# Will this change to a Trainium2 kernel pass its check?

The kernel runs 4 model parts in a row (lintf, samvit, mingru, tinystar) on the 8 cores of one Trainium2 chip. It is written with Tile and Bass and kept as a source tree under src/, which a build step joins into one file. The check builds it, runs it in the instruction-level simulator with the race detector on, and compares the outputs with a reference. The source before the change passes.

## The change

~~~diff
--- a/src/common/arena.py
+++ b/src/common/arena.py
@@ -7,7 +7,7 @@
     "w2": 61440,
     "w3": 11264,
     "w4": 27648,
-    "recv": 17664,
+    "recv": 16704,
     "act": 22528,
 }
 START = {}
--- a/src/common/exchange.py
+++ b/src/common/exchange.py
@@ -5,13 +5,13 @@
 CORES_PER_NODE = 128
 TO_FIRST = 4 * 16 + 4 * 8
 class Sent:
-    def __init__(self, here, there):
-        self.here, self.there = here, there
+    def __init__(self, here, there, ready):
+        self.here, self.there, self.ready = here, there, ready
 def _semaphores(p, name):
     return [p.tc.alloc_semaphore(f"{name}_{end}", fresh=True) for end in ("in", "out")]
-def _track(p, arrived, n, dst, sent, m, src):
+def _track(p, arrived, n, dst, sent, m, src, ready):
     p.foreign += [(arrived, n, dst), (sent, m, src)]
-    return Sent(Mark(sent, m), Mark(arrived, n))
+    return Sent(Mark(sent, m), Mark(arrived, n), flat(ready))
 def flat(marks):
     if isinstance(marks, (list, tuple)):
         return [m for part in marks for m in flat(part)]
@@ -25,7 +25,7 @@
     trigger = pool.remote_dma_broadcast_einops(dst, src, remote_sem=arrived, local_sem=sent, **how)
     if last:
         trigger.wait_op(last[-1].sem, last[-1].count, "sem-ge")
-    return _track(p, arrived, trigger.ins.remote_sem_inc(), dst, sent, pool.remote_dma_broadcast_local_sem_inc, src)
+    return _track(p, arrived, trigger.ins.remote_sem_inc(), dst, sent, pool.remote_dma_broadcast_local_sem_inc, src, ready)
 def gather(p, name, every, mine, ready):
     return _broadcast(p, name, every, mine, ready, repeat="R p f -> S p R f")
 def scatter(p, name, out, mine, ready, pattern="R p S f -> S p R f", **sizes):
@@ -40,7 +40,7 @@
                 pool.wait_ge(m.sem, m.count)
             pool.remote_dma(theirs, mine, remote_sem=arrived, local_sem=sent, pid=peer.peer_pid, routing_id=peer.peer_routing_id, dma_engine_mask=peer.peer_dma_mask)
     n = bin(peer.peer_dma_mask).count("1")
-    return [_track(p, arrived, n, theirs, sent, n, mine) for (arrived, sent), (_, theirs, mine, _) in zip(ends, sends)]
+    return [_track(p, arrived, n, theirs, sent, n, mine, ready) for (arrived, sent), (_, theirs, mine, ready) in zip(ends, sends)]
 def share(p, name, slots, mine, ready):
     ends = [_semaphores(p, f"{name}{k}") for k in range(2)]
     pool, sent = p.nc.gpsimd, ends[0][1]
@@ -72,4 +72,5 @@
             pool.nop().then_inc(sent, len(pieces) * 16 - own)
     for gathered, mine in pieces:
         p.foreign += [(arrived, len(pieces) * TO_FIRST, gathered), (sent, len(pieces) * 16, mine(0))]
+    return Mark(sent, len(pieces) * 16)
 
--- a/src/common/slots.py
+++ b/src/common/slots.py
@@ -9,8 +9,6 @@
     ("s.halves1", (128, 256), BF16),
     ("m.pieces", (128, 8, 160), BF16),
     ("m.gT", (128, 8, 40), BF16),
-    ("m.h2", (128, 2, 160), BF16),
-    ("m.far", (128, 160), BF16),
     ("t.h2s", (128, 8, 72), BF16),
     ("t.shares", (96, 8, 96), BF16),
 ]) + pack("const", 5504, ("l_attend", "t_sum"), [("t.all", (96, 8, 96), BF16)])
--- a/src/common/stream.py
+++ b/src/common/stream.py
@@ -27,9 +27,10 @@
     def unpark(self, *names):
         for name in names:
             self.issue(self.parked.pop(name))
-    def hold(self, mark):
-        if mark is not None:
-            self.nc.sync.wait_ge(mark.sem, mark.count)
+    def hold(self, marks):
+        for mark in marks if isinstance(marks, list) else [marks]:
+            if mark is not None:
+                self.nc.sync.wait_ge(mark.sem, mark.count)
     def issue(self, batch):
         self.live[batch.name] = self.load(batch.loads, getattr(self.nc, batch.queue))
     def load(self, loads, engine):
--- a/src/common/thin.py
+++ b/src/common/thin.py
@@ -6,14 +6,13 @@
     return slice(128 * k, 128 * k + 128)
 def view(bank, tiles, rows):
     return bank.ap[:, 0 : tiles * rows].rearrange("p (k r) -> p k r", k=tiles)
-def turned_product(p, bank, w, steps, rows, tiles, ready=None, onto=False, pitch=None):
-    pitch = pitch or rows
+def turned_product(p, bank, w, steps, rows, tiles, ready=None, onto=False):
     for i, (k, x, *marks) in enumerate(steps):
         for j in range(tiles):
             last = i == len(steps) - 1 and j == tiles - 1
             lane = p.pe.after(ready, marks, None if onto else bank.free)
             m = (lane if last else lane.quiet).matmul(
-                bank.ap[:, j * pitch : j * pitch + rows], w[:, k, tile(j)], x,
+                bank.ap[:, j * rows : j * rows + rows], w[:, k, tile(j)], x,
                 start=i == 0 and j == 0 and not onto, stop=last, skip_group_check=True)
     return m
 def onto_tiles(p, out, steps, ready):
--- a/src/lintf/mlp.py
+++ b/src/lintf/mlp.py
@@ -41,12 +41,13 @@
     spin(p, 2, 2)
     h2 = norm(p, x1, gap)
     there, here = exchange.share(p, "h2", [t("l.h2s")[:, k, :] for k in range(2)], t("l.h2T").rearrange("p k r -> p (k r)"), h2)
-    p.stream.through("s.wk", after=here)
+    p.stream.through("s.far", after=h2)
     m = chain(p, bank.ap, [bias_row(p, t("l.rows"), C.ROW_DOWN, ALL, 128)], bank.free, part="next")
     bank.free = p.residual = p.act.after(m).copy(t("l.x1z")[:, 0, :], bank.ap)
     behind()
     spin(p, 2, 2)
     pace(p, 2, 3, t("l.xn"), h2)
+    p.dve.after(here)
     return [product(p, slot, there[slot]) for slot in range(2)]
 def send(p, slot, side, part):
     t, bank = p.t, p.bank[PARTS[slot]]
--- a/src/main.py
+++ b/src/main.py
@@ -7,8 +7,6 @@
     for n in ("b_q", "b_k", "b_v", "b_up"):
         spec["samvit_" + n] = ("core_a",)
     spec["samvit_pos_bias"] = spec["samvit_w_down"] = ("core_a", None)
-    spec["mingru_w_mgate"] = spec["mingru_w_mup"] = (None, "core_a")
-    spec["mingru_w_mdown"] = ("core_a", None)
     for n in ("w_y", "w_u", "w_f"):
         spec["mingru_" + n] = (None, ALL)
     spec["mingru_b_u"] = spec["mingru_b_f"] = (ALL,)
--- a/src/mingru/config.py
+++ b/src/mingru/config.py
@@ -4,7 +4,6 @@
 OWN = 64
 CRIT, REST = 12, 28
 ROWS = CRIT + REST
-BOTH = 2 * ROWS
 LENGTH = 320
 BIAS_U, BIAS_F, GAIN_M, GAIN_A, SHIFTED = 0, 1, 2, 6, 14
 
--- a/src/mingru/loads.py
+++ b/src/mingru/loads.py
@@ -3,8 +3,9 @@
 def batches(p):
     i, t = (lambda n: p.ins["mingru_" + n]), p.t
     w = lambda name, src: Batch("m." + name, [(t("m." + name), tiled(i(src)))])
-    deep = lambda name, src, last, first=0, part="": Batch("m." + name + part, pieces(t("m." + name), plain(i(src)), first, last, 2))
+    def deep(name, src, tiles, step):
+        return [Batch(f"m.{name}{k // step}", pieces(t("m." + name), plain(i(src)), k, k + step, 2)) for k in range(0, tiles, step)]
     vec = tall_loads([i("b_u"), i("b_f"), i("g_m")], t("m.tall")) + wide_loads([i("g_a")], t("m.wide")) + wide_loads([i("b_o")], t("m.rows"))
     gates = [w("wf", "w_f"), w("wu", "w_u"), w("wy", "w_y")]
-    return [Batch("m.vec", vec, "scalar")], gates, [deep("wo", "w_o", 4, 0, "0"), deep("wo", "w_o", 8, 4, "1")], [deep("gate", "w_mgate", 4), deep("up", "w_mup", 4), deep("down", "w_mdown", 6)]
+    return [Batch("m.vec", vec, "scalar")], gates, deep("wo", "w_o", 8, 4), deep("gate", "w_mgate", 4, 2) + deep("up", "w_mup", 4, 2) + deep("down", "w_mdown", 12, 4)
 
--- a/src/mingru/mlp.py
+++ b/src/mingru/mlp.py
@@ -1,4 +1,3 @@
-from src.common import exchange
 from src.common.isa import ALU, FN
 from src.common.mm import bias_col, chain
 from src.common.thin import onto_tiles, rms_norm, rows_again, tile, turned_product, view
@@ -6,46 +5,41 @@
 from src.common.warm import spin
 from src.mingru import config as C
 RESIDUAL = 7
-RING = ((1, 2), (3, 4))
-HALF = 3
-def rows_of(p, who):
-    return view(p.bank[RESIDUAL], 4, C.BOTH)[:, :, who * C.ROWS : (who + 1) * C.ROWS]
+RING = ((1, 2), (3, 4), (5, 6))
+PART = 4
 def early(p, y1):
     t, bank = p.t, p.bank[RESIDUAL]
     steps = [(k, *step) for k in range(4) for step in ((t("m.y1")[:, tile(k)], t("m.order")), bias_col(p, t("m.rows"), 0, tile(k), C.ROWS))]
-    return onto_tiles(p, rows_of(p, 0), steps, [y1, bank.free])
+    return onto_tiles(p, view(bank, 4, C.ROWS), steps, [y1, bank.free])
+def hidden(p, h2):
+    t, marks = p.t, []
+    for c, (gb, ub) in enumerate(RING):
+        part = slice(PART * c, PART * c + PART)
+        for b, w, landed in ((gb, t("m.gate"), p.stream.mark("m.gate0", "m.gate1")), (ub, t("m.up"), p.stream.mark("m.up0", "m.up1"))):
+            for n in range(PART):
+                steps = [(w[:, k, tile(PART * c + n)], t("m.h2T")[:, k, :]) for k in range(4)]
+                m = chain(p, p.bank[b].ap[:, n * C.ROWS : (n + 1) * C.ROWS], steps, [h2, landed, p.bank[b].free])
+            if b == gb:
+                p.bank[gb].free = g = p.act.after(m).activation(t("m.sg")[:, part, :], view(p.bank[gb], PART, C.ROWS), FN.Silu)
+        p.bank[ub].free = m = p.dve.after(m, g).tensor_tensor(t("m.hid")[:, part, :], view(p.bank[ub], PART, C.ROWS), t("m.sg")[:, part, :], ALU.mult)
+        marks.append(m)
+    return marks
 def stage(p, trail):
     t, rows, bank = p.t, C.ROWS, p.bank[RESIDUAL]
-    x1, h2T = rows_of(p, 0), t("m.h2")[:, 0, :]
+    x1 = view(bank, 4, rows)
     steps = [(r, t("m.gT")[:, r, :]) for r in range(8)]
-    m = turned_product(p, bank, t("m.wo"), steps, rows, 4, [trail.there, p.stream.mark("m.wo0", "m.wo1")], onto=True, pitch=C.BOTH)
+    m = turned_product(p, bank, t("m.wo"), steps, rows, 4, [trail.there, p.stream.mark("m.wo0", "m.wo1")], onto=True)
     sq = p.act.after(m).activation(t("m.sq"), x1, FN.Square)
     spin(p, 1, 2)
     gain = t("m.cols")[:, C.GAIN_M : C.GAIN_M + 4]
-    h2 = rms_norm(p, h2T.rearrange("p (k r) -> p k r", k=4), x1, t("m.sq"), gain, (t("m.xg"), t("m.root")), C.EPS, p.bank[0], sq)
+    h2 = rms_norm(p, t("m.h2T"), x1, t("m.sq"), gain, (t("m.xg"), t("m.root")), C.EPS, p.bank[0], sq)
     p.act.engine.preload_act_table(FN.Silu)
-    (far,) = exchange.swap(p, ("m_h2", t("m.h2")[:, 1, :], h2T, h2))
-    p.stream.through("t.wq1", after=far.here)
-    spin(p, 1, 3)
-    hid, both = [], t("m.h2").rearrange("p s (k r) -> p s k r", k=4)
-    for c, (gb, ub) in enumerate(RING):
-        for b, w in ((gb, t("m.gate")), (ub, t("m.up"))):
-            for n in range(HALF):
-                cols = slice(n * C.BOTH, (n + 1) * C.BOTH)
-                m = chain(p, p.bank[b].ap[:, cols], [(w[:, k, tile(HALF * c + n)], both[:, :, k, :]) for k in range(4)], [h2, far.there, p.stream.mark("m.gate", "m.up"), p.bank[b].free])
-            if b == gb:
-                g = p.act.after(m).activation(t("m.sg")[:, HALF * c : HALF * c + HALF, :], view(p.bank[gb], HALF, C.BOTH), FN.Silu)
-        hid.append(p.dve.after(m, g).tensor_tensor(t("m.hid")[:, HALF * c : HALF * c + HALF, :], view(p.bank[ub], HALF, C.BOTH), t("m.sg")[:, HALF * c : HALF * c + HALF, :], ALU.mult))
-        p.bank[gb].free, p.bank[ub].free = g, hid[-1]
-    steps = [(j, t("m.hid")[:, j, :], hid[j // HALF], p.stream.mark("m.down")) for j in range(2 * HALF)]
-    m = turned_product(p, bank, t("m.down"), steps, C.BOTH, 4, onto=True)
-    share = p.dve.after(m).tensor_copy(t("m.pT"), rows_of(p, 1))
-    (swapped,) = exchange.swap(p, ("m_p", t("m.far"), t("m.pT").rearrange("p k r -> p (k r)"), share))
-    p.stream.through("t.down", after=swapped.here)
-    other = t("m.far").rearrange("p (k r) -> p k r", k=4)
-    parts = [p.dve.after(swapped.there, share).tensor_tensor(t("m.yT")[:, :, s], x1[:, :, s], other[:, :, s], ALU.add) for s in (slice(0, C.CRIT), slice(C.CRIT, rows))]
-    bank.free = p.turned = parts[1]
-    return parts[0]
+    hid = hidden(p, h2)
+    steps = [(j, t("m.hid")[:, j, :], hid[j // PART], p.stream.mark(f"m.down{j // 4}")) for j in range(PART * len(RING))]
+    m = turned_product(p, bank, t("m.down"), steps, rows, 4, onto=True)
+    first, rest = (p.dve.after(m).tensor_copy(t("m.yT")[:, :, s], x1[:, :, s]) for s in (slice(0, C.CRIT), slice(C.CRIT, rows)))
+    bank.free = p.turned = rest
+    return first
 def output(p):
     t, bank = p.t, p.bank[1]
     m = rows_again(p, bank, t("m.yT"), p.turned)
--- a/src/mingru/plan.py
+++ b/src/mingru/plan.py
@@ -17,9 +17,9 @@
         ("m.wo", (128, 8, 512), BF16),
     ]),
     *pack("w1", 0, ("m_scan", M), [
-        ("m.gate", (128, 4, 768), BF16),
-        ("m.up", (128, 4, 768), BF16),
-        ("m.down", (128, 6, 512), BF16),
+        ("m.gate", (128, 4, 1536), BF16),
+        ("m.up", (128, 4, 1536), BF16),
+        ("m.down", (128, 12, 512), BF16),
     ]),
     *pack("act", 0, (A, T), [("m.y1", (64, 768), BF16)]),
     *pack("act", 2048, (A, M), [
@@ -38,9 +38,9 @@
         ("m.g", (128, 8, 40), BF16),
     ]),
     *pack("act", 12288, (A, T), [
-        ("m.sg", (128, 6, 80), F32),
-        ("m.hid", (128, 6, 80), BF16),
-        ("m.pT", (128, 4, 40), BF16),
+        ("m.sg", (128, 12, 40), F32),
+        ("m.hid", (128, 12, 40), BF16),
+        ("m.h2T", (128, 4, 40), BF16),
         ("m.yT", (128, 4, 40), BF16),
         ("m.y2", (40, 512), BF16),
     ]),
--- a/src/schedule.py
+++ b/src/schedule.py
@@ -52,28 +52,30 @@
             states = exchange.gather(p, "states", t("l.states"), t("l.mine").rearrange("p j f -> p (j f)"), mine)
             s_attend.empty(p)
             p.stream.unpark("s.vec", "s.rows")
-            p.stream.through("l.down1", after=states.here)
+            p.stream.through("s.wk", after=states.here)
             parts = l_mlp.stage(p, l_mix.stage(p, k, states), lambda: s_attend.ahead(p), lambda: s_attend.prepare(p))
             norm.roots(p)
             rows, ready = l_mlp.send(p, 0, side, parts[0])
-            p.stream.through("s.up2", after=rows.here)
-            late = lambda: rest.append(l_mlp.send(p, 1, side, parts[1])[1])
+            p.stream.through("s.down2", after=rows.ready)
+            late = lambda: rest.extend(l_mlp.send(p, 1, side, parts[1]))
             rest = []
             qk, v = s_attend.stage(p, l_mlp.output(p, 0, ready), late)
             folds = m_windows.prepare(p)
             mT = s_scores.stage(p, qk, v)
             (heads,) = exchange.swap(p, ("heads", t("s.other"), t("s.mT").rearrange("p j r -> p (j r)"), mT))
-            p.stream.through("t.kn1", after=heads.here)
+            p.stream.through("m.gate1", after=heads.ready)
             s_mlp.early(p, mT)
             own = lambda rank: t("l.y")[:, 1 - rank // 4, :]
-            other_work = lambda: exchange.to_first(p, "y0", [(slots.by_rank(p.gathered["y0"]), own)], l_mlp.output(p, 1, rest))
+            first_out = [(slots.by_rank(p.gathered["y0"]), own)]
+            other_work = lambda: rest.append(exchange.to_first(p, "y0", first_out, l_mlp.output(p, 1, rest[1])))
+            p.dve.after(heads.here)
             halves, tails = s_mlp.stage(p, heads, other_work)
-            p.stream.through("m.wo1", after=halves.here)
+            p.stream.through("m.up0", after=halves.ready)
             ready = m_windows.ahead(p)
             piece = m_windows.stage(p, folds, ready, halves.there)
             p.act.engine.preload_act_table(FN.Silu)
             pieces = exchange.gather(p, "pieces", t("m.pieces"), t("m.piece").rearrange("p k r -> p (k r)"), piece)
-            p.stream.through("m.up", after=pieces.here)
+            p.stream.through("m.down0", after=[pieces.here, rows.here, rest[0].here, rest[2]])
             y1 = m_windows.rows(p, tails.there)
             t_query.ahead(p)
             p.dve.after(p.stream.mark("t.vec")).tensor_scalar(t("t.eighth"), t("t.rows")[0:2, :], 0.125, None, ALU.mult)
@@ -82,7 +84,7 @@
             g = m_scan.stage(p, pieces, ready)
             norm.roots(p)
             trail = exchange.scatter(p, "trail", t("m.gT"), t("m.g"), g)
-            p.stream.through("m.down", after=trail.here)
+            p.stream.through("t.down", after=trail.ready)
             m_mlp.early(p, y1)
             t_keys.turn(p, range(5, 12), (3, 4, 5, 6))
             warm.spin(p, 1, 1)
@@ -94,7 +96,7 @@
             h2 = t_mlp.project(p, mT)
             h2s = exchange.gather(p, "h2s", t("t.h2s"), t("t.h2T").rearrange("p k r -> p (k r)"), h2)
             for name in p.gathered:
-                p.foreign.append((h2s.here.sem, h2s.here.count, p.gathered[name]))
+                p.foreign += [(m.sem, m.count, p.gathered[name]) for m in h2s.ready]
             t_mlp.rows(p)
             warm.spin(p, 6, 2)
             part = t_mlp.stage(p, h2s)
~~~

## Review

The diff replaces several waits on `here` marks by a new field `ready` in src/common/exchange.py, and adds a return value to to_first. Starting from that hunk: which semaphores do share, swap, gather and to_first increment, which marks does each returned object carry, and what does p.foreign record?

~~~text
$ cat -n src/common/exchange.py | sed -n '1,76p'
1	from concourse.libnrt import CoreAddress, get_dma_mask_from_physical, logical_to_physical_core_id
2	from concourse.replica_groups import get_cc_xor_peer_info
3	from src.common.isa import GROUP
4	from src.common.lanes import Mark
5	CORES_PER_NODE = 128
6	TO_FIRST = 4 * 16 + 4 * 8
7	class Sent:
8	    def __init__(self, here, there):
9	        self.here, self.there = here, there
10	def _semaphores(p, name):
11	    return [p.tc.alloc_semaphore(f"{name}_{end}", fresh=True) for end in ("in", "out")]
12	def _track(p, arrived, n, dst, sent, m, src):
13	    p.foreign += [(arrived, n, dst), (sent, m, src)]
14	    return Sent(Mark(sent, m), Mark(arrived, n))
15	def flat(marks):
16	    if isinstance(marks, (list, tuple)):
17	        return [m for part in marks for m in flat(part)]
18	    return [] if marks is None else [marks]
19	def _broadcast(p, name, dst, src, ready, **how):
20	    arrived, sent = _semaphores(p, name)
21	    pool, last = p.nc.gpsimd, flat(ready)
22	    p.pool.after(last[:-1])
23	    if not p.entered:
24	        how["bir_kernel_barrier"], p.entered = GROUP, True
25	    trigger = pool.remote_dma_broadcast_einops(dst, src, remote_sem=arrived, local_sem=sent, **how)
26	    if last:
27	        trigger.wait_op(last[-1].sem, last[-1].count, "sem-ge")
28	    return _track(p, arrived, trigger.ins.remote_sem_inc(), dst, sent, pool.remote_dma_broadcast_local_sem_inc, src)
29	def gather(p, name, every, mine, ready):
30	    return _broadcast(p, name, every, mine, ready, repeat="R p f -> S p R f")
31	def scatter(p, name, out, mine, ready, pattern="R p S f -> S p R f", **sizes):
32	    return _broadcast(p, name, out, mine, ready, rearrange=pattern, sizes=sizes or None)
33	def swap(p, *sends):
34	    ends = [_semaphores(p, name) for name, *_ in sends]
35	    pool = p.nc.gpsimd
36	    for arm in pool.switch_core_id(n=CORES_PER_NODE):
37	        peer = get_cc_xor_peer_info(arm.logical, 4)
38	        for (arrived, sent), (_, theirs, mine, ready) in zip(ends, sends):
39	            for m in flat(ready):
40	                pool.wait_ge(m.sem, m.count)
41	            pool.remote_dma(theirs, mine, remote_sem=arrived, local_sem=sent, pid=peer.peer_pid, routing_id=peer.peer_routing_id, dma_engine_mask=peer.peer_dma_mask)
42	    n = bin(peer.peer_dma_mask).count("1")
43	    return [_track(p, arrived, n, theirs, sent, n, mine) for (arrived, sent), (_, theirs, mine, _) in zip(ends, sends)]
44	def share(p, name, slots, mine, ready):
45	    ends = [_semaphores(p, f"{name}{k}") for k in range(2)]
46	    pool, sent = p.nc.gpsimd, ends[0][1]
47	    for arm in pool.switch_core_id(n=CORES_PER_NODE):
48	        peer, self_ = get_cc_xor_peer_info(arm.logical, 4), CoreAddress.from_physical(logical_to_physical_core_id(arm.logical))
49	        slot = 1 - arm.logical % 8 // 4
50	        for m in flat(ready):
51	            pool.wait_ge(m.sem, m.count)
52	        for pid, rid, mask in ((peer.peer_pid, peer.peer_routing_id, peer.peer_dma_mask), (self_.pnc, self_.rid, 0xFFFF & ~peer.peer_dma_mask)):
53	            pool.remote_dma(slots[slot], mine, remote_sem=ends[slot][0], local_sem=sent, pid=pid, routing_id=rid, dma_engine_mask=mask)
54	    n = bin(peer.peer_dma_mask).count("1")
55	    p.foreign += [(ends[k][0], n, slots[k]) for k in range(2)] + [(sent, 16, mine)]
56	    return [Mark(end[0], n) for end in ends], Mark(sent, 16)
57	def to_first(p, name, pieces, ready):
58	    arrived, sent = _semaphores(p, name)
59	    pool = p.nc.gpsimd
60	    for arm in pool.switch_core_id(n=CORES_PER_NODE):
61	        rank = arm.logical % 8
62	        here, there = (logical_to_physical_core_id(k) for k in (arm.logical, arm.logical - rank))
63	        first, mask = CoreAddress.from_physical(there), get_dma_mask_from_physical(here, there)
64	        for m in flat(ready):
65	            pool.wait_ge(m.sem, m.count)
66	        for gathered, mine in pieces:
67	            pool.remote_dma(gathered[rank], mine(rank), remote_sem=arrived, local_sem=sent, pid=first.pnc, routing_id=first.rid, dma_engine_mask=mask)
68	        own = len(pieces) * bin(mask).count("1")
69	        if rank:
70	            pool.nop().then_inc(arrived, len(pieces) * TO_FIRST)
71	        if own < len(pieces) * 16:
72	            pool.nop().then_inc(sent, len(pieces) * 16 - own)
73	    for gathered, mine in pieces:
74	        p.foreign += [(arrived, len(pieces) * TO_FIRST, gathered), (sent, len(pieces) * 16, mine(0))]
~~~

Those lines showed that a swap, a scatter and a gather return Mark(sent, m) as here and Mark(arrived, n) as there. The stream.py hunk changes hold(), which takes these marks. Which engine do held loads wait on, and what does through() issue before and after the hold?

~~~text
$ cat -n src/common/stream.py | sed -n '1,60p'
1	from src.common.isa import F32
2	from src.common.lanes import Mark
3	RING = 32
4	IN_FLIGHT = 4_000_000
5	class Batch:
6	    def __init__(self, name, loads, queue="sync"):
7	        self.name, self.loads, self.queue = name, loads, queue
8	class Stream:
9	    def __init__(self, program):
10	        self.nc = program.nc
11	        self.ring = [program.tc.alloc_semaphore(f"load{i}") for i in range(RING)]
12	        self.order, self.issued, self.parked = [], 0, {}
13	        self.begin()
14	    def begin(self):
15	        self.count, self.live, self.done, self.flying = [0] * RING, {}, [], []
16	    def add(self, batches):
17	        self.order += batches
18	    def through(self, name, after=None):
19	        self.hold(after)
20	        while True:
21	            batch = self.order.pop(0)
22	            self.issue(batch)
23	            if batch.name == name:
24	                return
25	    def park(self, batches):
26	        self.parked |= {b.name: b for b in batches}
27	    def unpark(self, *names):
28	        for name in names:
29	            self.issue(self.parked.pop(name))
30	    def hold(self, mark):
31	        if mark is not None:
32	            self.nc.sync.wait_ge(mark.sem, mark.count)
33	    def issue(self, batch):
34	        self.live[batch.name] = self.load(batch.loads, getattr(self.nc, batch.queue))
35	    def load(self, loads, engine):
36	        slot = self.issued % RING
37	        self.issued += 1
38	        if self.count[slot]:
39	            engine.wait_ge(self.ring[slot], self.count[slot])
40	        self.count[slot] += 16 * len(loads)
41	        mark = Mark(self.ring[slot], self.count[slot])
42	        if engine is self.nc.sync:
43	            self.make_room(sum(size_of(dst) for dst, _ in loads), mark)
44	        for dst, src in loads:
45	            engine.dma_start(out=dst, in_=src).then_inc(self.ring[slot], 16)
46	        self.done += [(mark, dst) for dst, _ in loads]
47	        return mark
48	    def make_room(self, size, mark):
49	        while self.flying and sum(n for n, _ in self.flying) + size > IN_FLIGHT:
50	            _, oldest = self.flying.pop(0)
51	            self.nc.sync.wait_ge(oldest.sem, oldest.count)
52	        self.flying.append((size, mark))
53	    def mark(self, *names):
54	        return [self.live.get(n) for n in names]
55	    def finish(self, done):
56	        for mark, ap in self.done:
57	            t = ap.tensor
58	            done.setdefault((mark.sem, mark.count), []).append(t[tuple(slice(None) for _ in t.shape)])
59	def size_of(ap):
60	    n = 4 if ap.dtype == F32 else 2
~~~

Held loads wait on nc.sync, and through() pops batches from order until the named one; make_room caps flying bytes at IN_FLIGHT, so a batch's size also sets waits. The schedule.py hunk moves the names and marks. Which batches join the order, and what stands around each changed through()?

~~~text
$ cat -n src/schedule.py | sed -n '1,80p'
1	from contextlib import ExitStack
2	from src.common import consts, exchange, norm, outputs, slots, warm
3	from src.common.isa import ALU, FN
4	from src.common.program import Program
5	from src.lintf import attend as l_attend
6	from src.lintf import loads as l_loads
7	from src.lintf import mix as l_mix
8	from src.lintf import mlp as l_mlp
9	from src.lintf import plan as l_plan
10	from src.mingru import config as m_config
11	from src.mingru import loads as m_loads
12	from src.mingru import mlp as m_mlp
13	from src.mingru import plan as m_plan
14	from src.mingru import scan as m_scan
15	from src.mingru import windows as m_windows
16	from src.samvit import attend as s_attend
17	from src.samvit import loads as s_loads
18	from src.samvit import mlp as s_mlp
19	from src.samvit import plan as s_plan
20	from src.samvit import scores as s_scores
21	from src.tinystar import attend as t_attend
22	from src.tinystar import keys as t_keys
23	from src.tinystar import loads as t_loads
24	from src.tinystar import mlp as t_mlp
25	from src.tinystar import plan as t_plan
26	from src.tinystar import query as t_query
27	from src.tinystar import total as t_total
28	PLAN = [*consts.PLAN, *slots.PLAN, *l_plan.PLAN, *s_plan.PLAN, *m_plan.PLAN, *t_plan.PLAN]
29	def fill(p, core):
30	    s_small, s_weights = s_loads.batches(p, core)
31	    m_small, gates, m_wo, m_mlp_weights = m_loads.batches(p)
32	    t_small, keys, values, t_first, t_late = t_loads.batches(p, core)
33	    for small in (s_small, m_small, t_small):
34	        p.stream.park(small)
35	    for batches in (s_weights, gates, keys, m_wo, m_mlp_weights, t_first, values, t_late):
36	        p.stream.add(batches)
37	def run(tc, ins, outs):
38	    with ExitStack() as stack, tc.manual_schedule():
39	        p = Program(tc, ins, outs, PLAN, stack)
40	        t, nc = p.t, p.nc
41	        p.stream.add(l_loads.batches(p))
42	        side = nc.vector.snap(nc.vector.partition_id() // 4)
43	        p.gathered = slots.gathered(p)
44	        with p.section("stack"):
45	            p.stream.through("l.rows2")
46	            core = nc.sync.partition_id()
47	            fill(p, core)
48	            norm.roots(p)
49	            consts.make(p)
50	            nc.gpsimd.remote_dma_hostgen_rebase()
51	            k, mine = l_attend.stage(p)
52	            states = exchange.gather(p, "states", t("l.states"), t("l.mine").rearrange("p j f -> p (j f)"), mine)
53	            s_attend.empty(p)
54	            p.stream.unpark("s.vec", "s.rows")
55	            p.stream.through("l.down1", after=states.here)
56	            parts = l_mlp.stage(p, l_mix.stage(p, k, states), lambda: s_attend.ahead(p), lambda: s_attend.prepare(p))
57	            norm.roots(p)
58	            rows, ready = l_mlp.send(p, 0, side, parts[0])
59	            p.stream.through("s.up2", after=rows.here)
60	            late = lambda: rest.append(l_mlp.send(p, 1, side, parts[1])[1])
61	            rest = []
62	            qk, v = s_attend.stage(p, l_mlp.output(p, 0, ready), late)
63	            folds = m_windows.prepare(p)
64	            mT = s_scores.stage(p, qk, v)
65	            (heads,) = exchange.swap(p, ("heads", t("s.other"), t("s.mT").rearrange("p j r -> p (j r)"), mT))
66	            p.stream.through("t.kn1", after=heads.here)
67	            s_mlp.early(p, mT)
68	            own = lambda rank: t("l.y")[:, 1 - rank // 4, :]
69	            other_work = lambda: exchange.to_first(p, "y0", [(slots.by_rank(p.gathered["y0"]), own)], l_mlp.output(p, 1, rest))
70	            halves, tails = s_mlp.stage(p, heads, other_work)
71	            p.stream.through("m.wo1", after=halves.here)
72	            ready = m_windows.ahead(p)
73	            piece = m_windows.stage(p, folds, ready, halves.there)
74	            p.act.engine.preload_act_table(FN.Silu)
75	            pieces = exchange.gather(p, "pieces", t("m.pieces"), t("m.piece").rearrange("p k r -> p (k r)"), piece)
76	            p.stream.through("m.up", after=pieces.here)
77	            y1 = m_windows.rows(p, tails.there)
78	            t_query.ahead(p)
79	            p.dve.after(p.stream.mark("t.vec")).tensor_scalar(t("t.eighth"), t("t.rows")[0:2, :], 0.125, None, ALU.mult)
80	            t_keys.turn(p, range(0, 5), (4, 5, 6, 7))
~~~

fill adds s_weights, gates, keys, m_wo, m_mlp_weights, t_first, values, t_late to the order, so through("m.gate1") after heads now also issues m.wo and gate0 and gate1 before halves; rest becomes sent, ready and the to_first mark. Lines past 80 are not in this listing. The arena hunk and pack() name regions: how are offsets and lifetimes in arena.py turned into tiles?

~~~text
$ cat -n src/common/arena.py | sed -n '1,70p'
1	from concourse import mybir
2	from src.common.isa import BF16, F32
3	STAGES = ("l_attend", "l_mlp", "s_attend", "s_mlp", "m_scan", "m_gates", "m_mlp", "t_attend", "t_mlp", "t_sum")
4	SIZES = {
5	    "const": 19968,
6	    "w1": 49152,
7	    "w2": 61440,
8	    "w3": 11264,
9	    "w4": 27648,
10	    "recv": 17664,
11	    "act": 22528,
12	}
13	START = {}
14	for _name, _size in SIZES.items():
15	    START[_name] = sum(SIZES[k] for k in START)
16	TOTAL = sum(SIZES.values())
17	WIDTH = {BF16: 2, F32: 4}
18	def pack(region, start, span, items):
19	    out, at = [], start
20	    for name, shape, dtype in items:
21	        free = WIDTH[dtype]
22	        for n in shape[1:]:
23	            free *= n
24	        out.append((name, START[region] + at, free, shape, dtype, (STAGES.index(span[0]), STAGES.index(span[1]))))
25	        at += (free + 31) // 32 * 32
26	    assert at <= SIZES[region], f"{region}: {at} bytes packed, {SIZES[region]} in the region"
27	    return out
28	def check(plan):
29	    assert len({p[0] for p in plan}) == len(plan), "two tensors of one name"
30	    for i, (a, at, n, _, _, span) in enumerate(plan):
31	        for b, bt, m, _, _, other in plan[:i]:
32	            if at < bt + m and bt < at + n and span[0] <= other[1] and other[0] <= span[1]:
33	                raise AssertionError(f"{a} and {b} share bytes in one stage")
34	class Arena:
35	    def __init__(self, tc, plan, stack):
36	        check(plan)
37	        nc = self.nc = tc.nc
38	        base = (nc.sbuf_base + 63) // 64 * 64
39	        pad = base - nc.sbuf_base
40	        stack.enter_context(nc.sbuf_tensor("arena", [128, TOTAL + pad], mybir.dt.uint8))
41	        self.plan = {p[0]: p for p in plan}
42	        self.base, self.placed = base, {}
43	        self.pairs = [stack.enter_context(nc.psum_tensor(f"pair{i}", [128, 2, 512], F32)) for i in range(4)]
44	    def ap(self, name):
45	        if name not in self.placed:
46	            _, at, _, shape, dtype, _ = self.plan[name]
47	            self.placed[name] = self.nc.alloc_sbuf_tensor_at(name, list(shape), dtype, offset=self.base + at)
48	        t = self.placed[name]
49	        return t[tuple(slice(None) for _ in shape_of(t))]
50	def shape_of(t):
51	    return t.shape
~~~

Offsets and life spans of the tiles decide whether the doubled m.gate, m.up and m.down in w1 of src/mingru/plan.py meet another tenant. Which pack() calls exist over the whole of src/, in which region, at which offset and with which life spans?

~~~text
$ grep -rnE 'pack\(|^    *\("[a-z]\.[A-Za-z0-9]+", \(|^[A-Z], .*=|^[A-Z] = ' src
src/tinystar/query.py:8:B = C.SEQS
src/tinystar/plan.py:5:    *pack("const", 4608, ("s_attend", S), [
src/tinystar/plan.py:6:        ("t.cols", (128, 40), F32),
src/tinystar/plan.py:7:        ("t.tall", (39, 128), BF16),
src/tinystar/plan.py:8:        ("t.sel", (12, 96), BF16),
src/tinystar/plan.py:9:        ("t.swap", (128, 128), BF16),
src/tinystar/plan.py:11:    *pack("const", 15616, (FIRST, S), [
src/tinystar/plan.py:12:        ("t.rows", (4, 768), BF16),
src/tinystar/plan.py:13:        ("t.eighth", (2, 768), BF16),
src/tinystar/plan.py:14:        ("t.pick", (12, 96), F32),
src/tinystar/plan.py:15:        ("t.void", (1, 63), BF16),
src/tinystar/plan.py:17:    *pack("w4", 0, (FIRST, A), [
src/tinystar/plan.py:18:        ("t.kn", (128, 12, 6, 64), BF16),
src/tinystar/plan.py:19:        ("t.vn", (128, 12, 6, 64), BF16),
src/tinystar/plan.py:21:    *pack("w4", 18432, ("s_mlp", A), [("t.kT", (128, 12, 3, 128), BF16)]),
src/tinystar/plan.py:22:    *pack("w1", 36864, ("m_scan", A), [
src/tinystar/plan.py:23:        ("t.wq", (128, 6, 768), BF16),
src/tinystar/plan.py:24:        ("t.wk", (128, 6, 2, 64), BF16),
src/tinystar/plan.py:25:        ("t.wv", (128, 6, 64), BF16),
src/tinystar/plan.py:27:    *pack("w2", 20480, ("m_scan", S), [
src/tinystar/plan.py:28:        ("t.wo", (128, 6, 768), BF16),
src/tinystar/plan.py:29:        ("t.up", (128, 6, 384), BF16),
src/tinystar/plan.py:30:        ("t.down", (128, 3, 768), BF16),
src/tinystar/plan.py:32:    *pack("act", 2048, (A, S), [
src/tinystar/plan.py:33:        ("t.c", (128, 6, 12), F32),
src/tinystar/plan.py:34:        ("t.sq", (128, 6, 12), BF16),
src/tinystar/plan.py:35:        ("t.cg", (128, 6, 12), F32),
src/tinystar/plan.py:36:        ("t.root", (128, 12), F32),
src/tinystar/plan.py:37:        ("t.hT", (128, 6, 12), BF16),
src/tinystar/plan.py:38:        ("t.xb", (128, 6, 12), BF16),
src/tinystar/plan.py:39:        ("t.qT", (128, 6, 12), BF16),
src/tinystar/plan.py:40:        ("t.vnew", (12, 64), BF16),
src/tinystar/plan.py:41:        ("t.top", (128, 3), F32),
src/tinystar/plan.py:42:        ("t.tot", (128, 3), F32),
src/tinystar/plan.py:43:        ("t.inv", (128, 3), F32),
src/tinystar/plan.py:44:        ("t.mT", (128, 6, 12), BF16),
src/tinystar/plan.py:45:        ("t.h2T", (128, 6, 12), BF16),
src/tinystar/plan.py:47:    *pack("act", 4096, (A, S), [
src/tinystar/plan.py:48:        ("t.qq", (128, 12, 32), BF16),
src/tinystar/plan.py:49:        ("t.mix", (128, 3, 64), BF16),
(171 lines in all)
~~~

check() compares only declared spans, so early loads and late sends need run-time order; t.wq lies at w1 36864. Open: m.gate loaded under a w1 tenant of s_mlp; s loads over l weights; sources of halves and trail overwritten, since the diff drops halves.here and trail.here. Starting from the plan.py hunk: where in act does m.g lie, and what lies in w1?

~~~text
$ cat -n src/mingru/plan.py | sed -n '1,50p'
1	from src.common.arena import pack
2	from src.common.isa import BF16, F32
3	FIRST, A, G, M, T = "l_attend", "m_scan", "m_gates", "m_mlp", "t_attend"
4	PLAN = [
5	    *pack("const", 1024, ("s_attend", M), [
6	        ("m.tall", (6, 128), BF16),
7	        ("m.wide", (1, 512), BF16),
8	        ("m.rows", (1, 512), BF16),
9	        ("m.cols", (128, 15), F32),
10	        ("m.fold", (128, 64), BF16),
11	        ("m.order", (64, 40), BF16),
12	    ]),
13	    *pack("w3", 0, (FIRST, M), [
14	        ("m.wy", (128, 4, 128), BF16),
15	        ("m.wu", (128, 4, 128), BF16),
16	        ("m.wf", (128, 4, 128), BF16),
17	        ("m.wo", (128, 8, 512), BF16),
18	    ]),
19	    *pack("w1", 0, ("m_scan", M), [
20	        ("m.gate", (128, 4, 768), BF16),
21	        ("m.up", (128, 4, 768), BF16),
22	        ("m.down", (128, 6, 512), BF16),
23	    ]),
24	    *pack("act", 0, (A, T), [("m.y1", (64, 768), BF16)]),
25	    *pack("act", 2048, (A, M), [
26	        ("m.xq", (128, 4, 40), BF16),
27	        ("m.sq", (128, 4, 40), BF16),
28	        ("m.xg", (128, 4, 40), F32),
29	        ("m.root", (128, 40), F32),
30	        ("m.piece", (128, 4, 40), BF16),
31	    ]),
32	    *pack("act", 5120, (A, M), [
33	        ("m.th", (128, 320), F32),
34	        ("m.keep", (128, 320), F32),
35	        ("m.feed", (128, 320), F32),
36	        ("m.trail", (128, 320), F32),
37	        ("m.side", (128, 320), F32),
38	        ("m.g", (128, 8, 40), BF16),
39	    ]),
40	    *pack("act", 12288, (A, T), [
41	        ("m.sg", (128, 6, 80), F32),
42	        ("m.hid", (128, 6, 80), BF16),
43	        ("m.pT", (128, 4, 40), BF16),
44	        ("m.yT", (128, 4, 40), BF16),
45	        ("m.y2", (40, 512), BF16),
46	    ]),
47	]
~~~

m.g lies at act 11520 (5120 plus five tiles of 1280 bytes) for 640 bytes; m.wo lies in w3 from l_attend on. m.piece is still held by pieces.here. Which samvit tiles lie at w1 0 to 36864 and until which stage, and which act bytes hold sources of sends?

~~~text
$ cat -n src/samvit/plan.py | sed -n '1,70p'
1	from src.common.arena import pack
2	from src.common.isa import BF16, F32
3	FIRST, A, M = "l_attend", "s_attend", "s_mlp"
4	PLAN = [
5	    *pack("const", 7360, (FIRST, M), [
6	        ("s.wide", (4, 768), BF16),
7	        ("s.tall", (6, 128), BF16),
8	        ("s.cols", (128, 66), F32),
9	        ("s.bup", (128, 12), BF16),
10	        ("s.rows", (3, 768), BF16),
11	        ("s.half", (3, 768), BF16),
12	    ]),
13	    *pack("w2", 0, (FIRST, M), [
14	        ("s.wq", (128, 6, 384), BF16),
15	        ("s.wk", (128, 6, 384), BF16),
16	        ("s.wv", (128, 6, 384), BF16),
17	        ("s.own", (128, 3, 768), BF16),
18	        ("s.far", (128, 3, 768), BF16),
19	        ("s.up", (128, 6, 1536), BF16),
20	        ("s.down", (128, 12, 768), BF16),
21	    ]),
22	    *pack("w4", 18432, (FIRST, A), [("s.hank", (128, 6, 224), BF16)]),
23	    *pack("act", 0, (A, M), [
24	        ("s.xn", (128, 768), BF16),
25	        ("s.mT", (128, 3, 128), BF16),
26	    ]),
27	    *pack("act", 4096, (A, M), [
28	        ("s.hT", (128, 6, 128), BF16),
29	        ("s.qT", (128, 3, 128), BF16),
30	        ("s.kT", (128, 3, 128), BF16),
31	        ("s.v", (128, 6, 64), BF16),
32	        ("s.top", (128, 2, 3), F32),
33	        ("s.pr", (128, 2, 3, 128), BF16),
34	        ("s.prT", (128, 2, 3, 128), BF16),
35	    ]),
36	    *pack("act", 11392, (A, A), [
37	        ("s.shifted", (128, 2, 3, 128), F32),
38	        ("s.inverse", (128, 3, 128), F32),
39	    ]),
40	    *pack("act", 11392, (M, M), [
41	        ("s.xh", (128, 768), F32),
42	        ("s.h2T", (128, 6, 128), BF16),
43	        ("s.hid", (128, 12, 128), BF16),
44	        ("s.part", (128, 768), BF16),
45	    ]),
46	]
~~~

The s weights from s.wq to s.down lie in w2 and s.hank in w4, so none of them meets m.gate in w1; s.mT, source of heads, is act 1536 to 2304 and meets m.xq at 2048. The remaining w1 tenants likely come from src/lintf/plan.py, imported by schedule.py. Which l tiles lie in w1 under m.gate, m.up and m.down?

~~~text
$ cat -n src/lintf/plan.py | sed -n '1,70p'
1	from src.common.arena import pack
2	from src.common.isa import BF16, F32
3	A, M, SAMVIT = "l_attend", "l_mlp", "s_mlp"
4	PLAN = [
5	    *pack("const", 1024, (A, M), [
6	        ("l.wide_a", (2, 512), BF16),
7	        ("l.wide_m", (2, 512), BF16),
8	        ("l.bup", (128, 8), BF16),
9	        ("l.cols", (128, 24), F32),
10	        ("l.rows", (5, 512), BF16),
11	    ]),
12	    *pack("w1", 0, (A, M), [
13	        ("l.wk", (128, 4, 512), BF16),
14	        ("l.wv", (128, 4, 512), BF16),
15	        ("l.wq", (128, 4, 512), BF16),
16	        ("l.wo", (128, 4, 512), BF16),
17	        ("l.up", (128, 4, 1024), BF16),
18	        ("l.down", (128, 8, 512), BF16),
19	    ]),
20	    *pack("w1", 32768, (M, SAMVIT), [
21	        ("l.q", (128, 2, 512), BF16),
22	        ("l.y", (128, 2, 512), BF16),
23	    ]),
24	    *pack("w1", 36864, (A, M), [("l.x1z", (128, 2, 512), F32)]),
25	    *pack("act", 0, (A, M), [
26	        ("l.x", (128, 512), BF16),
27	        ("l.xn", (128, 512), BF16),
28	        ("l.hT", (128, 4, 128), BF16),
29	        ("l.low", (128, 512), F32),
30	        ("l.exp", (128, 512), F32),
31	        ("l.k", (128, 512), BF16),
32	        ("l.v", (128, 8, 65), BF16),
33	        ("l.mine", (128, 4, 65), BF16),
34	        ("l.state", (128, 4, 65), BF16),
35	        ("l.qT", (128, 4, 128), BF16),
36	        ("l.den", (128, 2, 4, 1), F32),
37	        ("l.mix", (128, 8, 64), BF16),
38	        ("l.mT", (128, 4, 128), BF16),
39	        ("l.h2T", (128, 4, 128), BF16),
40	        ("l.hid", (128, 2, 8, 128), BF16),
41	    ]),
42	]
~~~

l.q and l.y lie at w1 32768 to 36864, under the last third of m.down, which queues behind the four-mark hold; l.wk, l.wv, l.wq lie under m.gate. The source m.g, act 11520 to 12160, loses trail.here. src/tinystar/plan.py lists t tiles from act 2048 on: do later lines place one on m.g or on s.part, act 19072 to 20608?

~~~text
$ cat -n src/tinystar/plan.py | sed -n '1,75p'
1	from src.common.arena import pack
2	from src.common.isa import BF16, F32
3	FIRST, A, M, S = "l_attend", "t_attend", "t_mlp", "t_sum"
4	PLAN = [
5	    *pack("const", 4608, ("s_attend", S), [
6	        ("t.cols", (128, 40), F32),
7	        ("t.tall", (39, 128), BF16),
8	        ("t.sel", (12, 96), BF16),
9	        ("t.swap", (128, 128), BF16),
10	    ]),
11	    *pack("const", 15616, (FIRST, S), [
12	        ("t.rows", (4, 768), BF16),
13	        ("t.eighth", (2, 768), BF16),
14	        ("t.pick", (12, 96), F32),
15	        ("t.void", (1, 63), BF16),
16	    ]),
17	    *pack("w4", 0, (FIRST, A), [
18	        ("t.kn", (128, 12, 6, 64), BF16),
19	        ("t.vn", (128, 12, 6, 64), BF16),
20	    ]),
21	    *pack("w4", 18432, ("s_mlp", A), [("t.kT", (128, 12, 3, 128), BF16)]),
22	    *pack("w1", 36864, ("m_scan", A), [
23	        ("t.wq", (128, 6, 768), BF16),
24	        ("t.wk", (128, 6, 2, 64), BF16),
25	        ("t.wv", (128, 6, 64), BF16),
26	    ]),
27	    *pack("w2", 20480, ("m_scan", S), [
28	        ("t.wo", (128, 6, 768), BF16),
29	        ("t.up", (128, 6, 384), BF16),
30	        ("t.down", (128, 3, 768), BF16),
31	    ]),
32	    *pack("act", 2048, (A, S), [
33	        ("t.c", (128, 6, 12), F32),
34	        ("t.sq", (128, 6, 12), BF16),
35	        ("t.cg", (128, 6, 12), F32),
36	        ("t.root", (128, 12), F32),
37	        ("t.hT", (128, 6, 12), BF16),
38	        ("t.xb", (128, 6, 12), BF16),
39	        ("t.qT", (128, 6, 12), BF16),
40	        ("t.vnew", (12, 64), BF16),
41	        ("t.top", (128, 3), F32),
42	        ("t.tot", (128, 3), F32),
43	        ("t.inv", (128, 3), F32),
44	        ("t.mT", (128, 6, 12), BF16),
45	        ("t.h2T", (128, 6, 12), BF16),
46	    ]),
47	    *pack("act", 4096, (A, S), [
48	        ("t.qq", (128, 12, 32), BF16),
49	        ("t.mix", (128, 3, 64), BF16),
50	        ("t.x1", (12, 768), BF16),
51	        ("t.hid", (128, 3, 96), BF16),
52	        ("t.res", (128, 6, 12), F32),
53	    ]),
54	    *pack("w2", 0, (A, S), [
55	        ("t.pr", (128, 3, 2, 384), BF16),
56	        ("t.prT", (128, 3, 6, 128), BF16),
57	    ]),
58	    *pack("w2", 9216, (M, S), [
59	        ("t.part", (96, 768), BF16),
60	        ("t.y", (96, 96), BF16),
61	    ]),
62	]
~~~

The terms of the act pack at 4096, 768, 384, 1536, 576 and 288, sum to 3552, so it ends at 7648. Open: who acts on p.foreign, now fed h2s.ready; whether bare after() emits a wait; how s_mlp fills halves. Where does src/ use these?

~~~text
$ grep -rnE 'foreign|def after|gathered|exchange\.swap|stream\.(through|unpark)|Batch\(|\.hid"\)|"s\.part"|"m\.xq"|finish\(|def deep|def norm|def quiet' src
src/tinystar/query.py:22:def norm(p, out, x, xb, order, gain, bias, ready, x_ready=None):
src/tinystar/mlp.py:30:    hid = up_gelu(p, t("t.hid"), x, t("t.up"), t("t.cols"), C.BIAS_UP, (0, 1, 3), h2s.there, [p.stream.mark("t.up")] * 3, per_bank=1)
src/tinystar/mlp.py:33:        steps = [(t("t.hid")[:, j, :], t("t.down")[:, j, C.COLS[c]], hid[j], p.stream.mark("t.down")) for j in range(3)]
src/tinystar/loads.py:15:        batches.append(Batch(f"t.{name}n{m}", loads))
src/tinystar/loads.py:25:    def deep(name, src, first, last, to=None):
src/tinystar/loads.py:26:        return Batch(f"t.{to or name}", pieces(t("t." + name), plain(i(src)), first, last, 2))
src/tinystar/loads.py:30:        Batch("t.vec", tall_loads([i(n) for n in C.TALL], t("t.tall")) + [
src/tinystar/loads.py:39:        Batch("t.pick", [(t("t.pick"), table[bass.ds(core, 1), :, :].rearrange("a i n -> (a i) n"))]),
src/tinystar/loads.py:43:    new = [Batch("t.wk", [(t("t.wk")[:, :, 0, :], plain(i("w_k")))]), Batch("t.wv", [(t("t.wv"), plain(i("w_v")))])]
src/tinystar/loads.py:45:        *[deep("wo", "w_o", k, k + 2, f"wo{k // 2}") for k in (0, 2, 4)], deep("up", "w_up", 0, 6), Batch("t.down", [(t("t.down"), plain(i("w_down")))])]
src/samvit/mlp.py:24:def norm(p, x1):
src/samvit/mlp.py:47:    p.stream.unpark("m.vec", "t.vec")
src/samvit/mlp.py:52:    hid = up_gelu(p, t("s.hid"), t("s.h2T"), t("s.up"), t("s.cols"), C.BIAS_UP, (0, 1, 6, 7), h2, [p.stream.mark("s.up0", "s.up1", "s.up2")] * 3, units=hidden(12))
src/samvit/mlp.py:57:        steps += [(t("s.hid")[:, j, :], t("s.down")[:, j, C.COLS[c]], hid[j], p.stream.mark(f"s.down{j // 4}")) for j in range(12)]
src/samvit/mlp.py:59:        m = p.bank[4 + c].free = p.dve.after(m, xh).tensor_tensor(t("s.part")[:, C.COLS[c]], out, t("s.xh")[:, C.COLS[c]], ALU.add)
src/samvit/mlp.py:60:        sent.append(exchange.scatter(p, f"halves{c}", t(f"s.halves{c}"), t("s.part")[:, C.COLS[c]], m, "R (m S j) c -> S (R m j) c", m=4, j=4))
src/samvit/plan.py:44:        ("s.part", (128, 768), BF16),
src/samvit/loads.py:11:    w = lambda name, src: Batch("s." + name, list(zip((t("s." + name)[:, 0:4, :], t("s." + name)[:, 4:6, :]), tiled(i(src), joined=True))))
src/samvit/loads.py:13:        Batch("s.vec", wide_loads([i(n) for n in C.WIDE], t("s.wide")) + tall_loads([i(n) for n in C.TALL], t("s.tall")) + [column_load(i("b_up"), t("s.bup"))]),
src/samvit/loads.py:14:        Batch("s.rows", wide_loads([i(n) for n in C.ROWS], t("s.rows"))),
src/samvit/loads.py:17:        Batch("s.hank", [(t("s.hank")[0:32, :, :], bass.AP(i("pos_bias").tensor, 384, [[1, 32], [1023, 6], [1, 224]]))]),
src/samvit/loads.py:21:        Batch("s.own", pieces(t("s.own"), pick(half), 0, 3)),
src/samvit/loads.py:22:        Batch("s.far", pieces(t("s.far"), pick(1 - half), 0, 3)),
src/samvit/loads.py:23:        *[Batch(f"s.up{c}", pieces(t("s.up"), up, 2 * c, 2 * c + 2)) for c in range(3)],
src/samvit/loads.py:24:        *[Batch(f"s.down{c}", pieces(t("s.down"), down, 4 * c, 4 * c + 4, 2)) for c in range(3)],
src/samvit/attend.py:25:def norm(p, rows):
src/schedule.py:43:        p.gathered = slots.gathered(p)
src/schedule.py:45:            p.stream.through("l.rows2")
src/schedule.py:54:            p.stream.unpark("s.vec", "s.rows")
src/schedule.py:55:            p.stream.through("l.down1", after=states.here)
src/schedule.py:59:            p.stream.through("s.up2", after=rows.here)
src/schedule.py:65:            (heads,) = exchange.swap(p, ("heads", t("s.other"), t("s.mT").rearrange("p j r -> p (j r)"), mT))
src/schedule.py:66:            p.stream.through("t.kn1", after=heads.here)
src/schedule.py:69:            other_work = lambda: exchange.to_first(p, "y0", [(slots.by_rank(p.gathered["y0"]), own)], l_mlp.output(p, 1, rest))
src/schedule.py:71:            p.stream.through("m.wo1", after=halves.here)
src/schedule.py:76:            p.stream.through("m.up", after=pieces.here)
src/schedule.py:85:            p.stream.through("m.down", after=trail.here)
src/schedule.py:92:            outs = [(slots.by_fours(p.gathered[name]), lambda rank, name=name: t("m." + name)) for name in ("y1", "y2")]
src/schedule.py:96:            for name in p.gathered:
src/schedule.py:97:                p.foreign.append((h2s.here.sem, h2s.here.count, p.gathered[name]))
(90 lines in all)
~~~

src/samvit/mlp.py:59-60 fills s.part on p.dve and sends it as halves, so the sources of halves and trail meet no later act tile listed in the four plans read. Still open: schedule.py:97 registers p.gathered against h2s.here, and the diff moves this to h2s.ready. From stream.finish(done): what does src/common/program.py, imported by schedule.py, do with foreign entries, and do lines there place p.gathered?

~~~text
$ cat -n src/common/program.py | sed -n '1,80p'
1	from contextlib import contextmanager
2	from src.common.arena import Arena
3	from src.common.lanes import EPOCH, Lane
4	from src.common.stream import Stream
5	class Bank:
6	    def __init__(self, ap):
7	        self.ap, self.free = ap, None
8	class Program:
9	    def __init__(self, tc, ins, outs, plan, stack):
10	        self.tc, self.nc = tc, tc.nc
11	        nc = tc.nc
12	        self.ins = {k: v[tuple(slice(None) for _ in v.shape)] for k, v in ins.items()}
13	        self.outs = [v[:, :] for v in outs]
14	        engines = dict(pe=nc.tensor, act=nc.scalar, dve=nc.vector, pool=nc.gpsimd)
15	        self.lanes = {k: Lane(k, e, tc.alloc_semaphore("lane_" + k)) for k, e in engines.items()}
16	        self.pe, self.act, self.dve, self.pool = (self.lanes[k] for k in engines)
17	        self.arena = Arena(tc, plan, stack)
18	        self.pairs = self.arena.pairs
19	        self.bank = [Bank(self.pairs[i // 2][:, i % 2, :]) for i in range(8)]
20	        self.stream = Stream(self)
21	        self.entered = False
22	    def t(self, name):
23	        return self.arena.ap(name)
24	    @contextmanager
25	    def section(self, name):
26	        done = {}
27	        EPOCH[0] += 1
28	        with self.tc.tile_critical(name=name, done=done):
29	            for lane in self.lanes.values():
30	                lane.begin()
31	            for bank in self.bank:
32	                bank.free = None
33	            self.stream.begin()
34	            self.foreign = []
35	            yield
36	            self.stream.finish(done)
37	            for sem, count, ap in self.foreign:
38	                done.setdefault((sem, count), []).append(whole(ap))
39	            for lane in self.lanes.values():
40	                assert lane.covered, f"{name}: the last instructions of {lane.name} raise nothing"
41	                if lane.count:
42	                    done.setdefault((lane.sem, lane.count), []).extend(whole(a) for a in lane.touched.values())
43	def whole(ap):
44	    t = ap.tensor
45	    return t[tuple(slice(None) for _ in t.shape)]
~~~

program.py:37-43 passes foreign only into done of tile_critical; every _track entry remains, so h2s.ready replaces only the extra entries, one for each buffer in p.gathered. p.gathered's place was not shown. m.xq at act 2048 still meets s.mT to 2304: in src/mingru/windows.py, imported by schedule.py, which engine writes it and after which wait?

~~~text
$ cat -n src/mingru/windows.py | sed -n '1,75p'
1	from src.common.isa import ALU
2	from src.common.mm import chain
3	from src.common.thin import rms_norm, view
4	from src.common.vectors import FOUR, columns
5	from src.mingru import config as C
6	N = C.OWN
7	def prepare(p):
8	    t, ident = p.t, p.t("ident")
9	    p.pool.after(p.empty).tensor_tensor(t("m.fold"), ident[:, 0:64], ident[:, 64:128], ALU.add)
10	    p.pool.tensor_copy(t("m.order")[:, 0 : C.CRIT], ident[:N, C.REST : C.ROWS])
11	    return p.pool.tensor_copy(t("m.order")[:, C.CRIT : C.ROWS], ident[:N, 0 : C.REST])
12	def ahead(p):
13	    t, cols = p.t, p.t("m.cols")
14	    m = columns(p, cols[:, 0 : C.SHIFTED], [(t("m.tall"), [slice(0, 128)]), (t("m.wide"), FOUR)], 2, p.stream.mark("m.vec"), p.act)
15	    return p.pool.after(m).tensor_scalar(cols[:, C.SHIFTED : C.SHIFTED + 1], cols[:, C.BIAS_F : C.BIAS_F + 1], C.SHIFT, 0.5, ALU.add, ALU.mult)
16	def stage(p, folds, ready, halves):
17	    t, bank = p.t, p.bank[0]
18	    out = view(bank, 4, C.ROWS)
19	    for k, s in enumerate(FOUR):
20	        lane = p.pe.after(folds, halves, bank.free)
21	        m = (lane if k == 3 else lane.quiet).matmul(out[:, k, :], t("s.halves0")[:, s], t("m.fold")[:, 0 : C.ROWS], start=True, stop=True)
22	    bank.free = x = p.dve.after(m).tensor_copy(t("m.xq"), out)
23	    sq = p.dve.after(x).tensor_tensor(t("m.sq"), t("m.xq"), t("m.xq"), ALU.mult)
24	    gain = t("m.cols")[:, C.GAIN_A : C.GAIN_A + 8 : 2]
25	    return rms_norm(p, t("m.piece"), t("m.xq"), t("m.sq"), gain, (t("m.xg"), t("m.root")), C.EPS, p.bank[1], [sq, ready])
26	def rows(p, tails):
27	    t, fold, low, high = p.t, p.t("m.fold"), p.bank[2], p.bank[3]
28	    a = chain(p, low.ap[:N, :], [(fold, t("s.halves0"))], low.free)
29	    b = chain(p, high.ap[:N, 0:256], [(fold, t("s.halves1"))], [tails, high.free])
30	    low.free = p.dve.after(a).tensor_copy(t("m.y1")[:, 0:512], low.ap[:N, :])
31	    high.free = p.act.after(b).copy(t("m.y1")[:, 512:768], high.ap[:N, 0:256])
32	    return [low.free, high.free]
~~~

windows.py:22 showed p.dve writing m.xq, so the added DVE wait on heads.here, which schedule.py places before m_windows.stage, precedes the overwrite of s.mT. The place of p.gathered, the bodies of lintf send and norm, and the emission by a bare after() in lanes.py were not read and stay open. Does the changed kernel build, run without a race and match the reference?

## Verdict

1. The change computes all 12 hidden tiles per core, drops two swaps and starts several loads on ready marks instead of sent marks.
2. Memory: m.gate, m.up and m.down take 12288 bytes each, end at w1 36864 and meet t.wq there without overlap. recv loses 640 + 320 = 960 bytes, matching 17664 to 16704.
3. m.down2 covers l.q and l.y (w1 32768 to 36864). Sync issues it after the hold on pieces.here, rows.here, rest[0].here and rest[2]. The last is sent at 16, the full total of exchange.py:67-72. m.gate and m.up cover l weights; their loads wait for marks of mT and s.part, likely later than those PE reads.
4. The s weights from s.wq to s.down lie in w2 and m.wo in w3 from l_attend on, so the earlier loads of these tiles meet no earlier tenant in the plans read.
5. s.mT meets m.xq; windows.py:22 writes it on DVE, behind the new heads.here wait. s.part and m.g lose their sent waits, but no later tile in the four plans covers them. l.h2T has the new DVE wait.
6. Order: each through() reaches at least as far as before, so marks exist; no wait cycle was found.
7. Open: bare after() in lanes.py, the type of norm's h2, and p.gathered under h2s.ready. program.py:37-43 keeps the arrival entries in done. This weighs most, and likely comes out harmless.

Forecast: passes.

## The check

~~~text
tile_stack_lintf_samvit_mingru_tinystar.py: 46 modules, 1709 lines
Relative error of output 0 in the simulator: 3.418e-03
Relative error of output 1 in the simulator: 4.462e-03
Relative error of output 2 in the simulator: 5.445e-03
Relative error of output 3 in the simulator: 6.439e-03
1 passed
~~~

## What the pass rests on

The check passed, so the marks open before proved harmless. The choice to test is rest[2] in the hold: heads and rows may also be ordered through the peer's replies, while y0 goes to the first core. From the m.down0 hunk and the tile l.y: which lines of src/lintf/mlp.py write and read l.y, and which waits surround the sends of rows?

~~~text
$ cat -n src/lintf/mlp.py | sed -n '28,85p'
28	                       C.column(cols, C.NORM_M, k, C.GAIN), C.column(cols, C.NORM_M, k, C.BIAS), turned)
29	        p.bank[b].free = m
30	        marks.append(m)
31	    return marks
32	def product(p, slot, there):
33	    t, part = p.t, p.bank[PARTS[slot]]
34	    landed = [p.stream.mark("l.up")] * 2
35	    xT = t("l.h2s")[:, slot, :].rearrange("p (k r) -> p k r", k=4)
36	    hid = up_gelu(p, t("l.hid")[:, slot, :, :], xT, t("l.up"), t("l.cols"), C.BIAS_UP, (0, 1), there, landed, units=hidden(8))
37	    steps = [(t("l.hid")[:, slot, j, :], t("l.down")[:, j, :], hid[j], p.stream.mark(f"l.down{j // 4}")) for j in range(8)]
38	    return chain(p, part.ap, steps, part.free)
39	def stage(p, x1, gap, behind):
40	    t, bank = p.t, p.bank[RESIDUAL]
41	    spin(p, 2, 2)
42	    h2 = norm(p, x1, gap)
43	    there, here = exchange.share(p, "h2", [t("l.h2s")[:, k, :] for k in range(2)], t("l.h2T").rearrange("p k r -> p (k r)"), h2)
44	    p.stream.through("s.far", after=h2)
45	    m = chain(p, bank.ap, [bias_row(p, t("l.rows"), C.ROW_DOWN, ALL, 128)], bank.free, part="next")
46	    bank.free = p.residual = p.act.after(m).copy(t("l.x1z")[:, 0, :], bank.ap)
47	    behind()
48	    spin(p, 2, 2)
49	    pace(p, 2, 3, t("l.xn"), h2)
50	    p.dve.after(here)
51	    return [product(p, slot, there[slot]) for slot in range(2)]
52	def send(p, slot, side, part):
53	    t, bank = p.t, p.bank[PARTS[slot]]
54	    own = 1 - side if slot == 0 else side
55	    residual = t("l.x1z")[:, bass.ds(own, 1), :].rearrange("p a n -> p (a n)")
56	    bank.free = p.dve.after(part, p.residual, p.empty).tensor_tensor(t("l.q")[:, slot, :], bank.ap, residual, ALU.add)
57	    (sent,) = exchange.swap(p, (f"q{slot}", t("l.qfar")[:, slot, :], t("l.q")[:, slot, :], bank.free))
58	    return sent, [sent.there, bank.free]
59	def output(p, slot, ready):
60	    t, s = p.t, slice(slot, slot + 1)
61	    return p.dve.after(ready).tensor_tensor(t("l.y")[:, s, :], t("l.q")[:, s, :], t("l.qfar")[:, s, :], ALU.add)
~~~

Line 61 writes l.y on p.dve and to_first then sends it by remote DMA; lines 43 to 57 show no later wait on the sent semaphore of y0. Whether the simulator reports an unordered read by a remote DMA is open. Where does lib/concourse describe races for remote DMAs or for DMA sources?

~~~text
$ grep -rnE 'RaceCondition|race_detect|race detector|race-detect|vector.?clock|happens.before' lib/concourse
(library or docs, not printed)
~~~

Whether the hold needs rest[2] depends on what else could order m.down2 behind the y0 send. From exchange.py's to_first, which returns Mark(sent, 16 per piece): where in src/ does the changed source use rest, to_first or an earlier wait of sync that could order m.down2 behind the y0 send?

~~~text
$ grep -rnE 'to_first|rest\b|rest\[|stream\.(through|hold)' src
src/schedule.py:45:            p.stream.through("l.rows2")
src/schedule.py:55:            p.stream.through("s.wk", after=states.here)
src/schedule.py:59:            p.stream.through("s.down2", after=rows.ready)
src/schedule.py:60:            late = lambda: rest.extend(l_mlp.send(p, 1, side, parts[1]))
src/schedule.py:61:            rest = []
src/schedule.py:66:            p.stream.through("m.gate1", after=heads.ready)
src/schedule.py:70:            other_work = lambda: rest.append(exchange.to_first(p, "y0", first_out, l_mlp.output(p, 1, rest[1])))
src/schedule.py:73:            p.stream.through("m.up0", after=halves.ready)
src/schedule.py:78:            p.stream.through("m.down0", after=[pieces.here, rows.here, rest[0].here, rest[2]])
src/schedule.py:87:            p.stream.through("t.down", after=trail.ready)
src/schedule.py:95:            mT = t_attend.stage(p, q, k, hT, lambda: exchange.to_first(p, "y1y2", outs, [y1, m_mlp.output(p)]))
src/common/exchange.py:57:def to_first(p, name, pieces, ready):
src/mingru/mlp.py:40:    first, rest = (p.dve.after(m).tensor_copy(t("m.yT")[:, :, s], x1[:, :, s]) for s in (slice(0, C.CRIT), slice(C.CRIT, rows)))
src/mingru/mlp.py:41:    bank.free = p.turned = rest
src/lintf/mlp.py:44:    p.stream.through("s.far", after=h2)
~~~

The grep over src/ showed line 78 as the sole use of rest[2]. The grep in lib/concourse pointed to race_detector.pyi, lines 41 and 141, which define RaceCondition and name a case raising it. Does that stub say that reads by DMA, and by a remote DMA of this core, count as accesses?

~~~text
$ cat -n lib/concourse/race_detector.pyi | sed -n '60,139p'
(library or docs, not printed)
~~~

The stub names the issuing core among the cores that track a remote DMA group. Its prove_dma_ring_prefix lets the completion of a DMA also prove reads registered up to a given position on the rings listed in the call. So pieces.here, queued on the pool after y0, might cover l.y without rest[2]. Starting from prove_dma_ring_prefix in that stub: which callers in lib/concourse apply it, and for remote DMAs too?

~~~text
$ grep -rnE 'prove_dma_ring_prefix|ring_prefix|proves_earlier_writes|remote.*(same ring|ring order|earlier descriptors)' lib/concourse
(library or docs, not printed)
~~~

The grep showed the stub's declaration and no Python caller, so whether pieces.here would by ring order cover the y0 read stays open. The hold at schedule.py:78 is therefore taken as one wait: its four sent marks give way to pieces.ready, so the load keeps its place. Does the race detector then report the load of m.down against the unfinished sends from l.q or l.y?

The hold at src/schedule.py:78 makes sync wait until the remote DMAs have read l.q, l.y and m.piece. m.down2 fills w1 32768 to 36864, which are the bytes of l.q and l.y. With pieces.ready alone, sync knows that m.piece was written, not that the send from l.y (y0) has finished reading. The load of m.down2 should then overwrite bytes of a send that nothing orders before it, and the run should stop with a RaceCondition.

~~~diff
--- a/src/schedule.py
+++ b/src/schedule.py
@@ -75,7 +75,7 @@
             piece = m_windows.stage(p, folds, ready, halves.there)
             p.act.engine.preload_act_table(FN.Silu)
             pieces = exchange.gather(p, "pieces", t("m.pieces"), t("m.piece").rearrange("p k r -> p (k r)"), piece)
-            p.stream.through("m.down0", after=[pieces.here, rows.here, rest[0].here, rest[2]])
+            p.stream.through("m.down0", after=pieces.ready)
             y1 = m_windows.rows(p, tails.there)
             t_query.ahead(p)
             p.dve.after(p.stream.mark("t.vec")).tensor_scalar(t("t.eighth"), t("t.rows")[0:2, :], 0.125, None, ALU.mult)
~~~

Data race: the simulator should stop with RaceCondition, likely on the DMA write of m.down into w1 against a remote DMA read of l.y or l.q.

~~~text
tile_stack_lintf_samvit_mingru_tinystar.py: 46 modules, 1709 lines
E   concourse.bass_interp.WorkerRaceCondition: Worker process crashed during simulation: 1 (exit code 1), 2 (exit code 1), 3 (exit code 1), 4 (exit code 1), 5 (exit code 1), 6 (exit code 1), 7 (exit code 1), 8 (exit code 1)
E   Worker 1 raised bass_rust.RaceCondition: Single-core race (core 0)
E   WRITE(timed_kernel/m.down_149) without proper synchronization with prior op READ(timed_kernel/l.y_1682) that updates y0_out to 16, but this WRITE only waited on y0_out >= 0. The prior op reads the source of core 0's remote-DMA group 6: 1 of 1 directions arrived; core 0 semaphore 149: arrival value 24, this WRITE is ordered after 0 (semaphore values counted in increments since the start of the program). Both are SDMA packets (numbered per (queue, engine) ring, over the whole run, in the order their producers registered them): prior is packets on hostgen queue block 1 (after this core's REBASE #1) engines 0,1,2,3,4,5,6,7,8,9,10,11,12,13,14,15 (#2 on engine 0); current is packets on HWDGE queue of SP (qSPDynamicHW) engines 0,1,2,3,4,5,6,7,8,9,10,11,12,13,14,15 (#72 on engine 0): different DMA queues, and nothing but a waited semaphore orders packets across queues. Remedy: wait the earlier DMA's semaphore before issuing the later one.
E   Prior Instruction I-2789 :  PL RemoteDMAHostgenTriggerAnt wait:S[lane_dve]>=54 out=[dt.bfloat16@gathered_y0_set:[[1, 1], [1, 65536]]] in=[dt.bfloat16@timed_kernel/l.y_1682_set+512:[[1024, 128], [1, 512]]] local_sem_update=SyncUpdate(sync_type='semaphore', id=150, ant_name='y0_out', update_mode='sem-add-imm', update_value=16, update_reg=None) dma_engine_masks=[65535] alu_ops=[0] n_srcs=[1] n_dsts=[1] dst_core_ids=[4] dst_routing_ids=[0] dst_write_sems=[149] dst_write_sem_names=['y0_in'] src_core_ids=[256] src_read_sems=[256] src_read_sem_names=['']  layer=timed_kernel
E   Current Instruction I-3651 :  SP DMACopy out=[dt.bfloat16@timed_kernel/m.down_149_set+5120:[[6144, 128], [512, 2], [1, 512]]] in=[dt.bfloat16@mingru_w_mdown_set+655360:[[512, 128], [65536, 2], [1, 512]]] queue=qSPDynamicHW mode=Copy oob_is_err=True cce_op=AluOpType.bypass single_packet=False ant_dge_precooked=True  update:S[load12]+=16 layer=timed_kernel
E   Prior READ AP: PhysicalAccessPattern(ap=[[1024, 128], [1, 512]], offset=512, dtype=dt.bfloat16, dynamic_ap_info=None, memref='timed_kernel/l.y_1682', memsetref='timed_kernel/l.y_1682_set', shape_register=None, bass_ap=None)
E   Current WRITE AP: PhysicalAccessPattern(ap=[[6144, 128], [512, 2], [1, 512]], offset=5120, dtype=dt.bfloat16, dynamic_ap_info=None, memref='timed_kernel/m.down_149', memsetref='timed_kernel/m.down_149_set', shape_register=None, bass_ap=None)
E   Shadow view of prior READ:653
E   Shadow view of current WRITE:1003
E   Prior Instruction Traceback:
E     File "test_sim_stack_lintf_samvit_mingru_tinystar.py", line 1161, in test_tile_stack_lintf_samvit_mingru_tinystar
E       _rtest()
E     File "test_sim_stack_lintf_samvit_mingru_tinystar.py", line 867, in test_tile_stack_lintf_samvit_mingru_tinystar
E       _ret = tile_stack_lintf_samvit_mingru_tinystar_kernel(tc, ins, outs)
E     File "src/main.py:16, in tile_stack_lintf_samvit_mingru_tinystar_kernel
E       schedule__run(tc, ins, outs)
E     File "src/schedule.py:72, in schedule__run
E       halves, tails = samvit_mlp__stage(p, heads, other_work)
E     File "src/samvit/mlp.py:51, in samvit_mlp__stage
E       gap()
E     File "src/schedule.py:70, in <lambda>
E       other_work = lambda: rest.append(common_exchange__to_first(p, "y0", first_out, lintf_mlp__output(p, 1, rest[1])))
E     File "src/common/exchange.py:67, in common_exchange__to_first
E       pool.remote_dma(gathered[rank], mine(rank), remote_sem=arrived, local_sem=sent, pid=first.pnc, routing_id=first.rid, dma_engine_mask=mask)
E   Current Instruction Traceback:
E     File "test_sim_stack_lintf_samvit_mingru_tinystar.py", line 1161, in test_tile_stack_lintf_samvit_mingru_tinystar
E       _rtest()
E     File "test_sim_stack_lintf_samvit_mingru_tinystar.py", line 867, in test_tile_stack_lintf_samvit_mingru_tinystar
E       _ret = tile_stack_lintf_samvit_mingru_tinystar_kernel(tc, ins, outs)
E     File "src/main.py:16, in tile_stack_lintf_samvit_mingru_tinystar_kernel
E       schedule__run(tc, ins, outs)
E     File "src/schedule.py:87, in schedule__run
E       p.stream.through("t.down", after=trail.ready)
E     File "src/common/stream.py:22, in through
E       self.issue(batch)
E     File "src/common/stream.py:35, in issue
E       self.live[batch.name] = self.load(batch.loads, getattr(self.nc, batch.queue))
E     File "src/common/stream.py:46, in load
E       engine.dma_start(out=dst, in_=src).then_inc(self.ring[slot], 16)
E   caused by RuntimeError: in instruction I-3651: OpDebugInfo(OpDebugInfoData { op_name: None, tensorizer_id: None, filename: Some("tile_stack_lintf_samvit_mingru_tinystar.py"), lineno: Some(149), bass_funcname: Some("common_stream__Stream.load"), kernel_name: Some("test_tile_stack_lintf_samvit_mingru_tinystar:timed_kernel"), 
E   (The other workers' errors are in this exception's `raised`, and on stderr.)
1 failed
~~~

## Why

The changed version passes with m.down at w1 24576 to 36864, over l.q and l.y. At src/schedule.py:78 sync waits on pieces.here, rows.here, rest[0].here and rest[2] before any load of m.down; rest[2] is to_first's sent mark, y0_out at 16. With pieces.ready in place of those four, the run stopped with RaceCondition: a load of m.down, issued from line 87, wrote bytes of l.y that the y0 send reads, ordered only after y0_out >= 0. The four marks went together, so the run does not isolate rest[2] from the other three; the printed report names no send from l.q.

In these runs l.y was safe where m.down shared none of its bytes (before the change) or was loaded behind the four sent marks (the passing version), and raced where pieces.ready replaced them.

Read before the verdict: src/common/exchange.py:1-76, src/common/stream.py:1-60, src/schedule.py:1-80, src/common/arena.py:1-70, src/mingru/plan.py:1-50, src/samvit/plan.py:1-70, src/lintf/plan.py:1-70, src/tinystar/plan.py:1-75, src/common/program.py:1-80, src/mingru/windows.py:1-75.
